# Will this change to a Trainium2 kernel pass its check?

The kernel runs 3 model parts in a row (bitnet, griffin, tinyllama) on the 8 cores of one Trainium2 chip. It is written with Tile and Bass and kept as a source tree under src/, which a build step joins into one file. The check builds it, runs it in the instruction-level simulator with the race detector on, and compares the outputs with a reference. The source before the change passes.

## The change

~~~diff
--- a/src/common/exchange.py
+++ b/src/common/exchange.py
@@ -28,6 +28,14 @@
         return sent
     def gather(self, every, mine, after=None):
         return self.send(every, mine, "R p f -> S p R f", after)
+    def scatter(self, every, mine, after=None):
+        sem = self.free.pop(0)
+        inc = self.cc.remote_dma_broadcast_einops(every, mine, remote_sem=sem, rearrange="R p S f -> S p R f")
+        if after is not None:
+            wait_for(self.tc, self.cc.last_trigger, after, "the landing bytes are free")
+        sent = self.cc.last_trigger
+        self.cc.wait_inc(sem, inc, acquire=[every])
+        return sent
     def stack(self, every, mine, after=None):
         return self.send(every, mine, "R p f -> S (R p) f", after)
 
--- a/src/griffin/down.py
+++ b/src/griffin/down.py
@@ -1,22 +1,29 @@
 from src.common.dims import ALU, CORES, P
 from src.common.matmul import Sum, Turns
-from src.griffin.config import FF_BLOCKS, T, TH, slot, tokens
-from src.griffin.up import hidden, landing
-def run(k, h, ready):
+from src.griffin.config import FF_BLOCKS, OWN_H, T, TH, slot, tokens
+from src.griffin.up import hidden
+def landing(k, h):
+    return k.ex.view("ex_a", OWN_H, 4096 + h * CORES * OWN_H)
+def project(k, h):
     nc, ar = k.nc, k.ar
-    hid = landing(k, h)
-    ps = [ar.bank(f"g_down{h}", j, (P, TH), k.f32) for j in range(2)]
-    sums = [Sum(nc, p[:], CORES * FF_BLOCKS) for p in ps]
-    def part(i, j):
-        return [(ar.sb("g_wd")[:, FF_BLOCKS * r + i, j * P : j * P + P], hid[:, r, hidden(i)]) for r in range(CORES)]
-    for blocks in ((0, 1), (2, 3)):
-        for j in range(2):
-            for i in blocks:
-                sums[j].add(part(i, j))
-            if 3 in blocks:
-                y, x2 = ar.sb("g_y")[:, j * T : j * T + T][:, tokens(h)], ar.sb("g_x2")[:, slot(h)][:, j * TH : (j + 1) * TH]
-                nc.vector.tensor_tensor(y, ps[j][:], x2, ALU.add)
-                ready(k, j)
+    hid, mine = ar.sb(f"g_hid{h}"), ar.sb(f"g_part{h}")
+    for n in range(4):
+        ps = ar.bank(f"g_down{h}", n, (P, 4, TH), k.f32)
+        for i in range(4):
+            at = (4 * n + i) * P
+            Sum(nc, ps[:, i, :], FF_BLOCKS).add([(ar.sb("g_wd")[:, c, at : at + P], hid[:, hidden(c)]) for c in range(FF_BLOCKS)])
+        (nc.scalar.copy if n % 2 else nc.vector.tensor_copy)(mine[:, 2 * n : 2 * n + 2, :], ps[:].rearrange("p (s j) t -> p s (j t)", j=2))
+    k.marks[f"y1_{h}"] = k.ex.scatter(landing(k, h), mine[:])
+def collect(k, h, ready):
+    nc, ar = k.nc, k.ar
+    got = landing(k, h)
+    for j in range(2):
+        at = slice(j * TH, (j + 1) * TH)
+        ps = ar.bank("g_sum", 2 * h + j, (P, TH), k.f32)
+        Sum(nc, ps[:], CORES).add([(ar.sb("ident")[:], got[:, r, at]) for r in range(CORES)])
+        y = ar.sb("g_y")[:, j * T : j * T + T][:, tokens(h)]
+        nc.vector.tensor_tensor(y, ps[:], ar.sb("g_x2")[:, slot(h)][:, at], ALU.add)
+        ready(k, j)
 def rows(k, h):
     ar = k.ar
     ps = Turns(k.nc, ar, "g_rows").bank((P, 2 * P))
--- a/src/griffin/plan.py
+++ b/src/griffin/plan.py
@@ -1,7 +1,7 @@
 from src.common.arena import Item
 from src.common.dims import BF, CORES, F32, P
 from src.common.stages import B_DOWN, B_UP, G_DOWN, G_GATE, G_OUT, G_PROJ, G_UP, T_OUT
-from src.griffin.config import CHUNKS, FF_BLOCKS, FF_OWN, OWN, T, TAPS, TH
+from src.griffin.config import CHUNKS, D, FF_BLOCKS, FF_OWN, OWN, OWN_H, T, TAPS, TH
 ITEMS = [
     Item("g_wu", (P, CHUNKS, 256), BF, B_UP, G_PROJ),
     Item("g_wy", (P, CHUNKS, 256), BF, B_UP, G_PROJ),
@@ -10,7 +10,7 @@
     Item("g_wo", (P, CHUNKS, 256), BF, B_UP, G_OUT),
     Item("g_wg", (P, CHUNKS, FF_OWN), BF, B_DOWN, G_UP),
     Item("g_wm", (P, CHUNKS, FF_OWN), BF, B_DOWN, G_UP),
-    Item("g_wd", (P, CORES * FF_BLOCKS, 256), BF, B_DOWN, G_DOWN),
+    Item("g_wd", (P, FF_BLOCKS, D), BF, B_DOWN, G_DOWN),
     Item("g_col", (P, 32), F32, B_DOWN, G_DOWN),
     Item("g_xg", (P, OWN), BF, B_DOWN, G_PROJ),
     Item("g_sq", (P, OWN), BF, B_DOWN, G_OUT),
@@ -29,6 +29,8 @@
     Item("g_mix", (P, OWN), BF, G_GATE, G_OUT),
     Item("g_x2", (P, OWN), F32, G_OUT, G_DOWN),
     Item("g_x2g", (P, OWN), BF, G_OUT, G_UP),
+    Item("g_part0", (P, CORES, OWN_H), BF, G_UP, G_DOWN),
+    Item("g_part1", (P, CORES, OWN_H), BF, G_UP, G_DOWN),
     Item("g_hid0", (P, FF_BLOCKS * TH), BF, G_UP, G_DOWN),
     Item("g_hid1", (P, FF_BLOCKS * TH), BF, G_UP, G_DOWN),
     Item("g_y", (P, OWN), BF, G_DOWN, T_OUT),
@@ -37,6 +39,6 @@
 BANKS = {
     "g_stat": (5,), "g_conv": (5, 1), "g_proj0": (0, 1, 2, 3), "g_proj1": (4, 6, 7, 0),
     "g_gates0": (0, 1, 6, 7), "g_gates1": (2, 3, 4, 0), "g_out0": (1, 6), "g_out1": (2, 3),
-    "g_up0": (0, 1, 2, 3), "g_up1": (4, 6, 7, 0), "g_down0": (1, 2), "g_down1": (3, 5), "g_rows": (4,),
+    "g_up0": (0, 1, 2, 3), "g_up1": (4, 6, 7, 0), "g_down0": (1, 2), "g_down1": (3, 5), "g_sum": (0, 4, 6, 7), "g_rows": (4,),
 }
 
--- a/src/griffin/up.py
+++ b/src/griffin/up.py
@@ -4,8 +4,6 @@
 from src.griffin.proj import landed, sums
 def hidden(j):
     return slice(j * TH, (j + 1) * TH)
-def landing(k, h):
-    return k.ex.view("ex_a", FF_BLOCKS * TH) if h else k.ex.view("ex_b", FF_BLOCKS * TH, 4096)
 def run(k, h):
     ar, held = k.ar, []
     acts = landed(k.ex.view("ex_b", OWN), h)
@@ -25,7 +23,4 @@
         act = op("act", lambda e: e.activation(t[0][:], t[0][:], ACT.Gelu_apprx_tanh), gate)
         op("dve", lambda e: e.tensor_tensor(hid[:, hidden(j)], t[0][:], t[1][:], ALU.mult), up, act)
     k.chain.run([*t, rstd, hid, *ps], body)
-    if j % 2:
-        at = slice(hidden(j - 1).start, hidden(j).stop)
-        k.marks["hidb"] = k.ex.gather(landing(k, h)[:, :, at], hid[:, at])
 
--- a/src/main.py
+++ b/src/main.py
@@ -19,7 +19,8 @@
 def input_shard_spec():
     return {
         **{f"bitnet_w_{w}": (None, EIGHT) for w in ("k", "v", "gate", "up")},
-        **{f"griffin_{w}": (None, EIGHT) for w in ("taps", "w_y", "w_u", "w_r", "w_i", "w_o", "w_mgate", "w_mup", "w_mdown")},
+        **{f"griffin_{w}": (None, EIGHT) for w in ("taps", "w_y", "w_u", "w_r", "w_i", "w_o", "w_mgate", "w_mup")},
+        "griffin_w_mdown": (EIGHT, None),
         **{f"griffin_{v}": (EIGHT,) for v in ("g_a", "b_y", "b_u", "rate", "b_r", "b_i", "b_o", "g_m")},
         "tinyllama_g_a": (EIGHT,),
         "tinyllama_w_o": (None, EIGHT),
--- a/src/schedule.py
+++ b/src/schedule.py
@@ -73,7 +73,7 @@
     tables_of_all(k)
     down.run(k, enter.ready)
     k.nc.scalar.preload_act_table(ACT.Gelu_apprx_tanh)
-    consts.warm(k.nc, k.ar, "warm0", 12)
+    consts.warm(k.nc, k.ar, "warm0", 8)
 def griffin(k):
     for h in range(2):
         proj.run(k, h)
@@ -83,20 +83,20 @@
         gates.run(k, h)
     k.stream.run("g_wm", "g_wd", after="g_0")
     for h in range(2):
-        cache.turn_keys(k, range(4 * h, 4 * h + 4))
         if h == 0:
             consts.warm(k.nc, k.ar, "warm0", 10)
         g_out.run(k, h)
-    cache.turn_keys(k, range(8, 12))
+    cache.turn_keys(k)
     k.stream.run("t_wk1", "t_wv", "t_wq", "t_v", after="x2b_0")
     down.rows(k)
     down.send(k)
     for h in range(2):
         g_up.run(k, h)
+        g_down.project(k, h)
     t_load.double_keys(k)
-    g_down.run(k, 0, lambda k, j: None)
+    g_down.collect(k, 0, lambda k, j: None)
     g_down.rows(k, 0)
-    g_down.run(k, 1, t_enter.ready)
+    g_down.collect(k, 1, t_enter.ready)
     k.stream.run("t_wo", after="y1")
     k.sinks[0].store(k.outs[0])
     k.nc.scalar.preload_act_table(ACT.Exp)
~~~

## Review

No result has been printed yet. The diff replaces a gathered down projection with partial sums, a scatter and a collect. This look asks how src/common/exchange.py chooses semaphores, views and waits.

~~~text
$ cat -n src/common/exchange.py | sed -n '1,80p'
1	from src.common.arena import Item
2	from src.common.dims import BF, CORES, F32, GROUPS, P
3	from src.common.order import wait_for
4	from src.common.stages import LAST, LOAD
5	SENDS = 40
6	BUFFERS = {"ex_a": (P, 9216, BF), "ex_b": (P, 9216, BF), "ex_t": (48, 2560, BF), "ex_p0": (CORES, 320, F32), "ex_p1": (CORES, 512, F32)}
7	ITEMS = [Item(n, (p, c), t, LOAD, LAST) for n, (p, c, t) in BUFFERS.items()]
8	class Exchange:
9	    def __init__(self, tc, stack, arena):
10	        self.tc, self.scope, self.ar = tc, stack, arena
11	        self.bufs = [arena.sb(n)[:] for n in BUFFERS]
12	    def claim(self, buf):
13	        self.bufs.append(buf)
14	    def open(self):
15	        self.cc = self.scope.enter_context(self.tc.collective(replica_groups=GROUPS, shared_outs=self.bufs, sems=SENDS))
16	        self.free = list(self.cc.sems)
17	    def view(self, name, width, at=0, rows=None):
18	        buf = self.ar.sb(name)
19	        n = buf.shape[0] if rows is None else rows
20	        return buf[:n, at : at + CORES * width].rearrange("p (r f) -> p r f", r=CORES)
21	    def send(self, every, mine, pattern, after=None):
22	        sem = self.free.pop(0)
23	        inc = self.cc.remote_dma_broadcast_einops(every, mine, remote_sem=sem, repeat=pattern)
24	        if after is not None:
25	            wait_for(self.tc, self.cc.last_trigger, after, "the landing bytes are free")
26	        sent = self.cc.last_trigger
27	        self.cc.wait_inc(sem, inc, acquire=[every])
28	        return sent
29	    def gather(self, every, mine, after=None):
30	        return self.send(every, mine, "R p f -> S p R f", after)
31	    def stack(self, every, mine, after=None):
32	        return self.send(every, mine, "R p f -> S (R p) f", after)
~~~

Each send takes a fresh semaphore, and the view starts at the given offset for 8*width columns of 9216 in ex_a. Other views of ex_a share its fixed buffer with the new landing. This look asks which lines of src/ use these buffers, the marks and the sends.

~~~text
$ grep -rnE 'ex_a|ex_b|marks|\.gather\(|\.stack\(|\.send\(|hidb|\.claim\(' src
src/griffin/gates.py:12:    sums(k, f"g_gates{h}", blocks, landed(k.ex.view("ex_b", OWN, 4096), h), leave)
src/griffin/gates.py:37:        k.marks[f"g_{h}"] = k.ex.gather(k.ex.view("ex_a", OWN)[:, :, slot(h)], mine)
src/griffin/down.py:30:    k.sinks[1].send(pieces)
src/griffin/proj.py:16:    every = k.ex.view("ex_b", OWN)
src/griffin/proj.py:57:    k.marks[f"u_{h}"] = k.ex.gather(k.ex.view("ex_b", OWN, 4096)[:, :, slot(h)], mine)
src/griffin/enter.py:14:    k.ex.stack(ar.sb("ex_p1")[:, at], part)
src/griffin/enter.py:15:    k.marks["y0"] = k.ex.gather(k.ex.view("ex_b", OWN)[:, :, at], ar.sb("g_xg")[:, at])
src/griffin/up.py:8:    return k.ex.view("ex_a", FF_BLOCKS * TH) if h else k.ex.view("ex_b", FF_BLOCKS * TH, 4096)
src/griffin/up.py:11:    acts = landed(k.ex.view("ex_b", OWN), h)
src/griffin/up.py:30:        k.marks["hidb"] = k.ex.gather(landing(k, h)[:, :, at], hid[:, at])
src/griffin/out.py:16:            k.marks[f"x2b_{h}"] = k.ex.gather(k.ex.view("ex_b", OWN)[:, :, slot(h)], mine)
src/griffin/out.py:19:    sums(k, f"g_out{h}", blocks, landed(k.ex.view("ex_a", OWN), h), leave)
src/griffin/out.py:22:    k.ex.stack(ar.sb("ex_p0")[:, tokens(h)], part)
src/schedule.py:93:    down.send(k)
src/schedule.py:107:    g_down.send(k)
src/common/rank0.py:15:        k.ex.claim(self.rows[:, :])
src/common/rank0.py:33:                wait_for(k.tc, copy, k.marks[after], "the exchange goes first")
src/common/kit.py:22:        self.marks = {}
src/common/stream.py:33:            wait_for(tc, section, self.k.marks[after], "the exchange goes first")
src/common/exchange.py:6:BUFFERS = {"ex_a": (P, 9216, BF), "ex_b": (P, 9216, BF), "ex_t": (48, 2560, BF), "ex_p0": (CORES, 320, F32), "ex_p1": (CORES, 512, F32)}
src/common/exchange.py:30:        return self.send(every, mine, "R p f -> S p R f", after)
src/common/exchange.py:32:        return self.send(every, mine, "R p f -> S (R p) f", after)
src/tinyllama/enter.py:12:        k.marks["y1"] = k.ex.gather(k.ex.view("ex_b", 2 * B), ar.sb("t_xg")[:].rearrange("p j b -> p (j b)"))
src/tinyllama/enter.py:15:        k.ex.stack(ar.sb("ex_p1")[:, :B], ar.sb("t_part")[:])
src/tinyllama/enter.py:19:    every = k.ex.view("ex_b", 2 * B).rearrange("p r (j b) -> p (r j) b", j=2)
src/tinyllama/out.py:7:    k.ex.gather(k.ex.view("ex_b", 4 * NB, MIX_AT), k.ar.sb("t_mixT")[:].rearrange("p m b -> p (m b)"))
src/tinyllama/out.py:10:    mix = k.ex.view("ex_b", 4 * NB, MIX_AT)
src/tinyllama/out.py:18:    k.ex.gather(k.ex.view("ex_b", 2 * B, OUT_AT), y[:].rearrange("p j b -> p (j b)"))
src/tinyllama/out.py:21:    got = k.ex.view("ex_b", 2 * B, OUT_AT)
src/bitnet/down.py:8:    hid, tail = k.ex.view("ex_a", FF_BLOCKS * T), k.ex.view("ex_t", T, rows=FF_TAIL)
src/bitnet/down.py:48:    k.sinks[0].send(pieces)
src/bitnet/up.py:27:    acts = moving(k.ex.view("ex_b", OWN))
src/bitnet/up.py:28:    landing = k.ex.view("ex_a", FF_BLOCKS * T)
src/bitnet/up.py:48:    k.ex.gather(k.ex.view("ex_t", T, rows=FF_TAIL), ar.sb("b_hidt")[:])
src/bitnet/up.py:52:    k.marks[f"hid_{j}"] = k.ex.gather(landing[:, :, j * T : (j + 1) * T], hid)
src/bitnet/attend.py:73:            k.marks["mix"] = k.ex.gather(k.ex.view("ex_a", OWN)[:, :, PARTS[j]], k.ar.sb("b_mix")[:, PARTS[j]])
src/bitnet/qkv.py:13:    k.marks["kv"] = k.ex.gather(k.ex.view("ex_b", 6 * KV_OWN), own[:].rearrange("p b n -> p (b n)"))
src/bitnet/qkv.py:16:    got = k.ex.view("ex_b", 6 * KV_OWN).rearrange("p r (b s n) -> p b r s n", b=3, s=2)
src/bitnet/out.py:11:    every = k.ex.view("ex_a", OWN)
src/bitnet/out.py:13:    landing = k.ex.view("ex_b", OWN)
(42 lines in all)
~~~

The diff relies on Item lifetimes and ar.bank for its memory. This look asks how src/common/arena.py places items and banks.

~~~text
$ cat -n src/common/arena.py | sed -n '1,80p'
1	from dataclasses import dataclass
2	from src.common.dims import row_bytes
3	SBUF_BYTES = 206 * 1024
4	BANK_BYTES = 2048
5	BANKS = 8
6	ALIGN = 64
7	@dataclass(frozen=True)
8	class Item:
9	    name: str
10	    shape: tuple
11	    dtype: object
12	    first: int
13	    last: int
14	    copies: int = 1
15	    def one(self):
16	        return -(-row_bytes(self.shape, self.dtype) // ALIGN) * ALIGN
17	    def bytes(self):
18	        return self.one() * self.copies
19	def pack(items):
20	    placed, offsets = [], {}
21	    for it in sorted(items, key=lambda i: (-i.bytes(), i.first, i.name)):
22	        live = sorted((o, o + n) for o, n, a, b in placed if a <= it.last and it.first <= b)
23	        at = 0
24	        for lo, hi in live:
25	            if lo - at >= it.bytes():
26	                break
27	            at = max(at, hi)
28	        assert at + it.bytes() <= SBUF_BYTES, f"arena: no room for {it.name} at {at}, {it.bytes()} bytes"
29	        assert it.name not in offsets, f"arena: {it.name} is listed twice"
30	        offsets[it.name] = at
31	        placed.append((at, it.bytes(), it.first, it.last))
32	    return offsets
33	class Arena:
34	    def __init__(self, tc, stack, items, banks):
35	        self.items = {it.name: it for it in items}
36	        self.offsets = pack(items)
37	        self.pool = stack.enter_context(tc.sbuf_pool(name="arena", bufs=1))
38	        self.banks = stack.enter_context(tc.psum_pool(name="banks", bufs=1))
39	        self.plan = banks
40	        self.tiles, self.turn, self.made = {}, {}, 0
41	    def _tile(self, it, copy):
42	        self.made += 1
43	        tag = f"{it.name}_{self.made}"
44	        return self.pool.tile(list(it.shape), it.dtype, name=tag, tag=tag, offset=self.offsets[it.name] + copy * it.one())
45	    def sb(self, name):
46	        if name not in self.tiles:
47	            self.tiles[name] = self._tile(self.items[name], 0)
48	        return self.tiles[name]
49	    def next(self, name):
50	        it = self.items[name]
51	        n = self.turn.get(name, 0)
52	        self.turn[name] = n + 1
53	        return self._tile(it, n % it.copies)
54	    def bank(self, name, i, shape, dtype):
55	        k = self.plan[name][i % len(self.plan[name])]
56	        assert k * BANK_BYTES + row_bytes(shape, dtype) <= BANKS * BANK_BYTES, shape
57	        self.made += 1
58	        tag = f"bank{k}_{self.made}"
59	        return self.banks.tile(list(shape), dtype, name=tag, tag=tag, offset=k * BANK_BYTES)
~~~

The source marks y1 in src/tinyllama/enter.py line 12, and pack places items by stage lifetimes while tiles are pinned by offset. This look asks for the schedule order in griffin.

~~~text
$ cat -n src/schedule.py | sed -n '77,150p'
77	def griffin(k):
78	    for h in range(2):
79	        proj.run(k, h)
80	    k.nc.scalar.preload_act_table(ACT.Exp)
81	    k.stream.run("t_k", "g_wg", after="u_1")
82	    for h in range(2):
83	        gates.run(k, h)
84	    k.stream.run("g_wm", "g_wd", after="g_0")
85	    for h in range(2):
86	        cache.turn_keys(k, range(4 * h, 4 * h + 4))
87	        if h == 0:
88	            consts.warm(k.nc, k.ar, "warm0", 10)
89	        g_out.run(k, h)
90	    cache.turn_keys(k, range(8, 12))
91	    k.stream.run("t_wk1", "t_wv", "t_wq", "t_v", after="x2b_0")
92	    down.rows(k)
93	    down.send(k)
94	    for h in range(2):
95	        g_up.run(k, h)
96	    t_load.double_keys(k)
97	    g_down.run(k, 0, lambda k, j: None)
98	    g_down.rows(k, 0)
99	    g_down.run(k, 1, t_enter.ready)
100	    k.stream.run("t_wo", after="y1")
101	    k.sinks[0].store(k.outs[0])
102	    k.nc.scalar.preload_act_table(ACT.Exp)
103	def tinyllama(k):
104	    consts.warm(k.nc, k.ar, "warm7", 10)
105	    t_enter.mine(k)
106	    g_down.rows(k, 1)
107	    g_down.send(k)
108	    t_enter.rstd(k)
109	    t_qkv.queries(k)
110	    t_qkv.keys(k)
111	    t_qkv.values(k)
112	    k.sinks[1].store(k.outs[1])
113	    t_attend.run(k)
114	    t_out.send_mix(k)
115	    consts.warm(k.nc, k.ar, "warm7", 8)
116	    t_out.project(k)
117	    t_out.finish(k)
118	def run(k):
119	    with k.tc.manual_schedule():
120	        bitnet(k)
121	        griffin(k)
122	        tinyllama(k)
~~~

The landing offset is 4096 + h*CORES*OWN_H. This look asks which values OWN_H, T, D, FF_BLOCKS and the stages have in src/.

~~~text
$ grep -rnE 'OWN_H|^(T|TH|D|OWN|FF_BLOCKS|FF_OWN|CHUNKS|P|CORES|TAPS|B)\b.*=|^def (slot|tokens)|^ +return slice|= range\(|LAST|T_LOAD' src
src/main.py:10:from src.common.stages import LAST
src/main.py:32:        arena = Arena(tc, stack, consts.items(LAST) + EXCHANGE + BITNET + GRIFFIN + TINYLLAMA, {**WARM, **b_banks, **g_banks, **t_banks})
src/griffin/config.py:1:T, D = 256, 2048
src/griffin/config.py:3:CHUNKS = D // 128
src/griffin/config.py:4:OWN = 2 * T
src/griffin/config.py:5:OWN_H = 2 * TH
src/griffin/config.py:7:TAPS = 4
src/griffin/config.py:9:FF_OWN = 512
src/griffin/config.py:10:FF_BLOCKS = FF_OWN // 128
src/griffin/config.py:11:def tokens(h):
src/griffin/config.py:12:    return slice(h * TH, (h + 1) * TH)
src/griffin/config.py:13:def slot(h):
src/griffin/config.py:14:    return slice(h * OWN_H, (h + 1) * OWN_H)
src/griffin/up.py:6:    return slice(j * TH, (j + 1) * TH)
src/common/stages.py:1:LOAD, B_IN, B_KV, B_Q, B_ATTN, B_OUT, B_UP, B_DOWN, G_PROJ, G_GATE, G_OUT, G_UP, G_DOWN, T_QKV, T_ATTN, T_OUT = range(16)
src/common/stages.py:2:LAST = T_OUT
src/common/dims.py:2:CORES = 8
src/common/dims.py:4:P = 128
src/common/consts.py:38:        return slice(self.n - n - self.first, self.n - self.first)
src/common/exchange.py:4:from src.common.stages import LAST, LOAD
src/common/exchange.py:7:ITEMS = [Item(n, (p, c), t, LOAD, LAST) for n, (p, c, t) in BUFFERS.items()]
src/tinyllama/config.py:1:B, D = 48, 2048
src/tinyllama/config.py:2:CHUNKS = D // 128
src/bitnet/config.py:1:T, D = 320, 2560
src/bitnet/config.py:2:CHUNKS = D // 128
src/bitnet/config.py:7:OWN = 2 * T + HALF_T
src/bitnet/config.py:10:FF_OWN = FF // 8
src/bitnet/config.py:11:FF_BLOCKS = FF_OWN // 128
~~~

The change leaves the weight loader out of the diff although g_wd changes its shape. This look asks which lines of src/ load or use g_wd, turn_keys and double_keys, or the mdown input.

~~~text
$ grep -rnE 'g_wd|mdown|turn_keys|double_keys|"ident"|warm0|g_rows|g_down|g_sum' src
src/main.py:22:        **{f"griffin_{w}": (None, EIGHT) for w in ("taps", "w_y", "w_u", "w_r", "w_i", "w_o", "w_mgate", "w_mup", "w_mdown")},
src/griffin/down.py:8:    ps = [ar.bank(f"g_down{h}", j, (P, TH), k.f32) for j in range(2)]
src/griffin/down.py:11:        return [(ar.sb("g_wd")[:, FF_BLOCKS * r + i, j * P : j * P + P], hid[:, r, hidden(i)]) for r in range(CORES)]
src/griffin/down.py:22:    ps = Turns(k.nc, ar, "g_rows").bank((P, 2 * P))
src/griffin/down.py:24:        k.nc.tensor.transpose(ps[:, j * P : j * P + P], ar.sb("g_y")[:, j * T + h * P : j * T + h * P + P], ar.sb("ident")[:])
src/griffin/proj.py:48:            k.nc.vector.tensor_scalar(k.ar.sb("g_diag")[:, i, j, :], k.ar.sb("ident")[:], tap, None, ALU.mult)
src/griffin/plan.py:13:    Item("g_wd", (P, CORES * FF_BLOCKS, 256), BF, B_DOWN, G_DOWN),
src/griffin/plan.py:40:    "g_up0": (0, 1, 2, 3), "g_up1": (4, 6, 7, 0), "g_down0": (1, 2), "g_down1": (3, 5), "g_rows": (4,),
src/griffin/load.py:4:WEIGHTS = {"wu": "u", "wy": "y", "wr": "r", "wi": "i", "wo": "o", "wg": "mgate", "wm": "mup", "wd": "mdown"}
src/schedule.py:5:from src.griffin import down as g_down
src/schedule.py:58:    qkv.turn_keys(k)
src/schedule.py:76:    consts.warm(k.nc, k.ar, "warm0", 12)
src/schedule.py:84:    k.stream.run("g_wm", "g_wd", after="g_0")
src/schedule.py:86:        cache.turn_keys(k, range(4 * h, 4 * h + 4))
src/schedule.py:88:            consts.warm(k.nc, k.ar, "warm0", 10)
src/schedule.py:90:    cache.turn_keys(k, range(8, 12))
src/schedule.py:96:    t_load.double_keys(k)
src/schedule.py:97:    g_down.run(k, 0, lambda k, j: None)
src/schedule.py:98:    g_down.rows(k, 0)
src/schedule.py:99:    g_down.run(k, 1, t_enter.ready)
src/schedule.py:106:    g_down.rows(k, 1)
src/schedule.py:107:    g_down.send(k)
src/common/consts.py:4:BANKS = {"warm0": (0,), "warm4": (4,), "warm7": (7,)}
src/common/consts.py:7:        Item("ident", (P, P), BF, 0, last),
src/common/consts.py:28:    nc.vector.tensor_copy(ar.sb("ident")[:], ar.sb("ident32")[:])
src/common/consts.py:53:        self.nc.tensor.transpose(ps[:, :n], self.ar.sb(rows)[:n, :], self.ar.sb("ident")[:n, :n])
src/common/matmul.py:21:        self.nc.tensor.transpose(out, block, self.ar.sb("ident")[:m, :m])
src/tinyllama/cache.py:4:def turn_keys(k, pairs=range(PAIRS)):
src/tinyllama/attend.py:15:    nc.tensor.matmul(s[:rows, S:], ar.sb("ident")[:rows, :rows], ar.sb("t_maskn")[:rows, rb, :], start=False, stop=True)
src/tinyllama/attend.py:61:        nc.tensor.transpose(ps[:, P * rb : P * rb + rows], ar.sb("t_mix")[:rows, rb, :], ar.sb("ident")[:rows, :rows])
src/tinyllama/load.py:15:def double_keys(k):
src/tinyllama/out.py:27:            nc.tensor.transpose(ps[:, i * P : i * P + P], block, ar.sb("ident")[:])
src/bitnet/norm_in.py:10:    xT, ident = ar.sb("b_xT"), ar.sb("ident")
src/bitnet/norm_in.py:38:                nc.tensor.transpose(ps[64 * h : 64 * h + 64, a : a + m], ar.sb("b_rope")[:m, i, b, :], ar.sb("ident")[:m, :m])
src/bitnet/attend.py:28:        nc.tensor.matmul(self.s[:m, at : at + rows.shape[1]], ar.sb("ident")[:m, :m], rows, start=False, stop=True)
src/bitnet/attend.py:43:            nc.tensor.transpose(ps[:w, c, :m], p[:m, a : a + w], ar.sb("ident")[:m, :m])
src/bitnet/qkv.py:24:def turn_keys(k):
src/bitnet/qkv.py:38:            nc.tensor.transpose(ps[:, a : a + m], out[:m, b, g, :], ar.sb("ident")[:m, :m])
~~~

FF_BLOCKS is 4 and OWN_H is 2*TH; src/griffin/load.py line 4 maps wd to mdown. This look asks how load.py slices g_wd.

~~~text
$ cat -n src/griffin/load.py | sed -n '1,50p'
1	from src.common.dims import P
2	from src.griffin.config import TAPS
3	COLUMNS = ("g_a", "b_y", "b_u", "rate", "b_r", "b_i", "b_o", "g_m")
4	WEIGHTS = {"wu": "u", "wy": "y", "wr": "r", "wi": "i", "wo": "o", "wg": "mgate", "wm": "mup", "wd": "mdown"}
5	def weight(name):
6	    return lambda k, t: [(t[:], k.ins[name].rearrange("(k p) n -> p k n", p=P))]
7	LOADS = {f"g_{item}": weight(f"griffin_w_{name}") for item, name in WEIGHTS.items()}
8	def columns(k):
9	    for name in COLUMNS:
10	        k.cols.add("g_" + name, k.ins["griffin_" + name].rearrange("(j p) -> j p", p=P))
11	    k.cols.add("g_taps", k.ins["griffin_taps"].rearrange("t (j p) -> (t j) p", p=P))
12	    assert TAPS == 4
~~~

The weight loader reads any multiple of 128 rows as (k p), so 512 rows of width 2048 fit g_wd. The change calls cache.turn_keys once for the default range after both g_out runs. This look asks which banks and tiles src/tinyllama/cache.py uses.

~~~text
$ cat -n src/tinyllama/cache.py | sed -n '1,50p'
1	from src.common.matmul import Turns
2	from src.common.dims import P
3	from src.tinyllama.config import E, PAIRS, S, SC
4	def turn_keys(k, pairs=range(PAIRS)):
5	    ar = k.ar
6	    turns = Turns(k.nc, ar, "t_cache")
7	    for i in pairs:
8	        ps = turns.bank((P, S))
9	        for o in range(2):
10	            for c in range(SC):
11	                turns.turn(ps[o * E : o * E + E, c * P : c * P + P], ar.sb("t_k")[:, 2 * i + o, c * E : c * E + E])
12	        turns.leave(ar.sb("t_kT")[:, i, :], ps[:])
~~~

This look asks how src/griffin/up.py writes hid, since project reads it at once.

~~~text
$ cat -n src/griffin/up.py | sed -n '1,45p'
1	from src.common.dims import ACT, ALU
2	from src.griffin.config import FF_BLOCKS, OWN, TH
3	from src.griffin.out import rstd_spread, rstd_sum
4	from src.griffin.proj import landed, sums
5	def hidden(j):
6	    return slice(j * TH, (j + 1) * TH)
7	def landing(k, h):
8	    return k.ex.view("ex_a", FF_BLOCKS * TH) if h else k.ex.view("ex_b", FF_BLOCKS * TH, 4096)
9	def run(k, h):
10	    ar, held = k.ar, []
11	    acts = landed(k.ex.view("ex_b", OWN), h)
12	    for j in range(FF_BLOCKS):
13	        sums(k, f"g_up{h}", [(ar.sb(w), j) for w in ("g_wg", "g_wm")], acts, lambda i, ps: held.append(ps), 2 * j)
14	        if j == 0:
15	            rstd_sum(k, h)
16	            continue
17	        if j == 1:
18	            rstd_spread(k, h)
19	            pair(k, h, 0, held[:2])
20	        pair(k, h, j, held[-2:])
21	def pair(k, h, j, ps):
22	    t, rstd, hid = [k.ar.next("g_tmp") for _ in range(2)], k.ar.sb(f"g_rstd{h}"), k.ar.sb(f"g_hid{h}")
23	    def body(op):
24	        gate, up = (op("dve", lambda e, i=i: e.tensor_tensor(t[i][:], ps[i][:], rstd[:], ALU.mult)) for i in range(2))
25	        act = op("act", lambda e: e.activation(t[0][:], t[0][:], ACT.Gelu_apprx_tanh), gate)
26	        op("dve", lambda e: e.tensor_tensor(hid[:, hidden(j)], t[0][:], t[1][:], ALU.mult), up, act)
27	    k.chain.run([*t, rstd, hid, *ps], body)
28	    if j % 2:
29	        at = slice(hidden(j - 1).start, hidden(j).stop)
30	        k.marks["hidb"] = k.ex.gather(landing(k, h)[:, :, at], hid[:, at])
~~~

Four accumulation groups now share one PSUM bank. This look asks what docs/ says on the start flag, accumulation and zero regions in a bank.

~~~text
$ grep -rnE 'start=|zero region|accumulat.*bank|pending|dead.*writ|write block|512.byte|512 B' docs
(library or docs, not printed)
~~~

In docs/trainium-docs/memories/02-psum.md, line 14 puts the zero region at the whole 2 KiB bank on the quadrants that the matmul writes, and line 169 says that the simulator's group check lets one group be open per bank and quadrant, closed by stop=True; the groups of project are closed one after another. Scatter is the first use of an indexed source in the printed lines, with R and S split. This look asks which rearrange patterns and checks lib/concourse states for the broadcast.

~~~text
$ grep -rnE 'rearrange="[^"]*S|"R p S|S p R|rearrange.*(all-to-all|scatter|sender|rank)|must be the (first|outer)' lib/concourse
(library or docs, not printed)
~~~

For rearrange, integration.py line 6970 sends with the pattern R S e to S R e, the scatter's axis swap. A weight load can be chained behind a send by a mark. This look asks what src/common/stream.py waits on and in which queue, and how it splits a tile of the new g_wd shape.

~~~text
$ cat -n src/common/stream.py | sed -n '1,60p'
1	from src.common.order import wait_for
2	RING = {"big": 6, "small": 12}
3	ROWS = 512
4	def cut(out, in_):
5	    rows = 1
6	    for d in out.shape[:-1]:
7	        rows *= d
8	    if rows <= ROWS or len(out.shape) < 3:
9	        return [(out, in_)]
10	    step, n = max(1, ROWS // (rows // out.shape[1])), out.shape[1]
11	    return [(out[:, a : min(a + step, n)], in_[:, a : min(a + step, n)]) for a in range(0, n, step)]
12	class Stream:
13	    def __init__(self, k, loads):
14	        self.k, self.loads, self.fine = k, loads, False
15	        self.sems = {q: [k.tc.alloc_semaphore(f"{q}{i}", fresh=True) for i in range(n)] for q, n in RING.items()}
16	        self.turn = dict.fromkeys(RING, 0)
17	    def run(self, *items, after=None, queue="big"):
18	        for item in items:
19	            self._load(item, after, queue)
20	            after = None
21	    def _load(self, item, after, queue):
22	        tc, tile = self.k.tc, self.k.ar.sb(item)
23	        pieces = self.loads[item](self.k, tile)
24	        if self.fine:
25	            pieces = [piece for pair in pieces for piece in cut(*pair)]
26	        engine = tc.nc.sync if queue == "big" else tc.nc.scalar
27	        sem = self.sems[queue][self.turn[queue] % RING[queue]]
28	        self.turn[queue] += 1
29	        with tc.tile_critical(done={(sem, 16 * len(pieces)): [tile[:]]}) as section:
30	            for out, in_ in pieces:
31	                engine.dma_start(out=out, in_=in_).then_inc(sem, 16)
32	        if after is not None:
33	            wait_for(tc, section, self.k.marks[after], "the exchange goes first")
~~~

stream.py gives six semaphores in turn: by schedule order t_wq takes t_k's and t_v takes g_wg's. The moved turn_keys no longer precedes x2b_0. Y1 goes after both collects. The rule for a semaphore used twice was not read; that hazard stays open.

## Verdict

1. Down projection becomes local partial sums, a scatter into ex_a and an eight-way sum; g_wd is split by rows (load.py line 6 fits it), turn_keys moves behind g_out.
2. Landings: ex_a columns 4096 to 8192 of 9216 (TH 128); the g gathers end at 8*512=4096. Bitnet down reads ex_a, but each core's later x2b sends, which up.py line 11 consumes, likely follow those reads.
3. y1 into ex_b: the sender has summed every core's partials, each following that core's g_up matmuls.
4. Arrivals: exchange.py pops a fresh slot and wait_inc acquires the landing. integration.py line 6970 uses the same axis swap.
5. PSUM: 4*128*4=2048 bytes, one bank; groups close in turn, which 02-psum.md allows.
6. SBUF: g_wd keeps 16384 bytes; two parts add 8192 in G_UP to G_DOWN. The packing was not computed in full: open, likely fits.
7. Heaviest risk: t_wq takes t_k's semaphore (six in turn), and x2b_0 no longer implies that PE waited for t_k. Before the change t_v likewise took g_wg's semaphore, with g_wg read only later in up.py line 13, and that passed. Tile likely orders the reuse; the rule was not read, so it stays open.
8. Bf16 rounding of the partials is likely within tolerance; this too is open. Weighed together: passes.

Forecast: passes.

## The check

~~~text
tile_stack_bitnet_griffin_tinyllama.py: 45 modules, 1673 lines
Relative error of output 0 in the simulator: 5.188e-03
Relative error of output 1 in the simulator: 6.729e-03
Relative error of output 2 in the simulator: 6.807e-03
1 passed
~~~

## What the pass rests on

The check passed with errors 5.188e-03, 6.729e-03 and 6.807e-03, so the forecast verdict held, though the packing, the reuse rule and the rounding were not shown. This run asks whether the arrival wait named by acquire in scatter orders collect's reads after the partial sums.

The acquire=[every] of scatter in src/common/exchange.py makes collect in src/griffin/down.py read the landing only once the partial sums of the other cores have arrived. The patch acquires the second half of every core's 256 columns, the j=1 half. The tensor engine reads the j=0 half first, so those matmuls against ident lose the arrival wait, and no line read supplies another. The remote writes into ex_a and the local reads of them should then be unordered.

~~~diff
--- a/src/common/exchange.py
+++ b/src/common/exchange.py
@@ -31,6 +31,7 @@
     def scatter(self, every, mine, after=None):
         sem = self.free.pop(0)
         inc = self.cc.remote_dma_broadcast_einops(every, mine, remote_sem=sem, rearrange="R p S f -> S p R f")
+        every = every[:, :, every.shape[2] // 2 :]
         if after is not None:
             wait_for(self.tc, self.cc.last_trigger, after, "the landing bytes are free")
         sent = self.cc.last_trigger
~~~

Data race: the build should succeed, and the race detector likely raises RaceCondition on ex_a between a remote DMA write of the scatter and a tensor engine matmul of collect with j=0.

~~~text
tile_stack_bitnet_griffin_tinyllama.py: 45 modules, 1674 lines
E   concourse.bass_interp.WorkerRaceCondition: Worker process crashed during simulation: 1 (exit code 1), 2 (exit code 1), 3 (exit code 1), 4 (exit code 1), 5 (exit code 1), 6 (exit code 1), 7 (exit code 1), 8 (exit code 1)
E   Worker 1 raised bass_rust.RaceCondition: Multi-core race on ex_a_1_100: prior op issued by core 0, current op issued by core 0 (detected on core 0)
E   READ(ex_a_1_100) without proper synchronization with prior op WRITE(ex_a_1_100) that updates collective_25_88 to 2, but this READ only waited on collective_25_88 >= 0.
E   Prior Instruction I-3078 :  PL RemoteDMABroadcastHostgenTriggerAnt wait:S[Activation_88]>=83 out=[dt.bfloat16@ex_a_1_100_set+4096:[[9216, 128], [1, 2048]]] in=[dt.bfloat16@g_part0_288_3005_set:[[2048, 128], [1, 2048]]] contiguous_bytes=512 remote_sem=147 remote_sem_name=collective_25_88 local_sem_update=SyncUpdate(sync_type='semaphore', id=174, ant_name='DMAHOSTGEN2_88', update_mode='sem-add-imm', update_value=16, update_reg=None) src_stride_d=512 src_stride_i=262144 src_stride_j=0 dst_stride_s=512 dst_stride_i=262144 dst_stride_j=0 dim_i=128 dim_j=1 dst_shared=False cce=0 cce_dtype=0 replica_group_size=8 port_peer_only=False  layer=timed_kernel
E   Current Instruction I-3356 :  PE Matmult wait:S[DMAHOSTGEN2_88]>=128 out=[dt.float32@bank0_319_3355_set:[[128, 128], [1, 128]]] in=[dt.bfloat16@ex_a_1_100_set+4096:[[9216, 128], [1, 128]], dt.bfloat16@ident_10_125_set:[[128, 128], [1, 128]]] start_tensor_calc=True stop_tensor_calc=False tile_size=(128, 128) tile_position=(0, 0) ldweights=False  layer=timed_kernel
E   Prior WRITE AP: PhysicalAccessPattern(ap=[[9216, 128], [1, 256]], offset=4096, dtype=dt.bfloat16, dynamic_ap_info=None, memref='ex_a_1_100', memsetref='ex_a_1_100_set', shape_register=None, bass_ap=None)
E   Current READ AP: PhysicalAccessPattern(ap=[[9216, 128], [1, 128]], offset=4096, dtype=dt.bfloat16, dynamic_ap_info=None, memref='ex_a_1_100', memsetref='ex_a_1_100_set', shape_register=None, bass_ap=None)
E   Shadow view of prior WRITE:1889
E   Shadow view of current READ:1910
E   Prior Instruction Traceback:
E     File "test_sim_stack_bitnet_griffin_tinyllama.py", line 1161, in test_tile_stack_bitnet_griffin_tinyllama
E       _rtest()
E     File "test_sim_stack_bitnet_griffin_tinyllama.py", line 867, in test_tile_stack_bitnet_griffin_tinyllama
E       _ret = tile_stack_bitnet_griffin_tinyllama_kernel(tc, ins, outs)
E     File "src/main.py:34, in tile_stack_bitnet_griffin_tinyllama_kernel
E       schedule__run(common_kit__Kit(tc, stack, ins, outs, arena, {**bitnet_load__LOADS, **griffin_load__LOADS, **tinyllama_load__LOADS}))
E     File "src/schedule.py:121, in schedule__run
E       schedule__griffin(k)
E     File "src/schedule.py:95, in schedule__griffin
E       griffin_down__project(k, h)
E     File "src/griffin/down.py:16, in griffin_down__project
E       k.marks[f"y1_{h}"] = k.ex.scatter(griffin_down__landing(k, h), mine[:])
E     File "src/common/exchange.py:33, in scatter
E       inc = self.cc.remote_dma_broadcast_einops(every, mine, remote_sem=sem, rearrange="R p S f -> S p R f")
E     File "concourse/tile.py", line 989, in remote_dma_broadcast_einops
E     File "concourse/bass.py", line 830, in remote_dma_broadcast_einops
E   Current Instruction Traceback:
E     File "test_sim_stack_bitnet_griffin_tinyllama.py", line 1161, in test_tile_stack_bitnet_griffin_tinyllama
E       _rtest()
E     File "test_sim_stack_bitnet_griffin_tinyllama.py", line 867, in test_tile_stack_bitnet_griffin_tinyllama
E       _ret = tile_stack_bitnet_griffin_tinyllama_kernel(tc, ins, outs)
E     File "src/main.py:34, in tile_stack_bitnet_griffin_tinyllama_kernel
E       schedule__run(common_kit__Kit(tc, stack, ins, outs, arena, {**bitnet_load__LOADS, **griffin_load__LOADS, **tinyllama_load__LOADS}))
E     File "src/schedule.py:121, in schedule__run
E       schedule__griffin(k)
E     File "src/schedule.py:97, in schedule__griffin
E       griffin_down__collect(k, 0, lambda k, j: None)
E     File "src/griffin/down.py:23, in griffin_down__collect
...
E     File "src/common/matmul.py:7, in add
E       self.nc.tensor.matmul(self.out, lhsT, rhs, start=self.done == 0, stop=self.done == self.n - 1)
E   caused by RuntimeError: in instruction I-3356: OpDebugInfo(OpDebugInfoData { op_name: None, tensorizer_id: None, filename: Some("tile_stack_bitnet_griffin_tinyllama.py"), lineno: Some(603), bass_funcname: Some("common_matmul__Sum.add"), kernel_name: Some("test_tile_stack_bitnet_griffin_tinyllama:timed_kernel"), 
E   (The other workers' errors are in this exception's `raised`, and on stderr.)
1 failed
~~~

## Why

In src/common/exchange.py, scatter takes a fresh semaphore and its wait_inc names the whole landing in acquire=[every], so the matmuls of collect in src/griffin/down.py read ex_a after the partial sums have arrived. With acquire cut to the second half of each core's columns, the detector raised RaceCondition: the scatter of g_part0 wrote ex_a from column 4096, and the PE matmul I-3356 read there having waited on collective_25_88 only to >= 0, where the write updates it to 2. That run isolates this wait alone; the SBUF packing, the reuse of t_k's stream semaphore by t_wq and the bf16 rounding passed but were not isolated. In these runs, reads of a landing held where acquire named all of it, and failed where they touched a half that it left out.

Read before the verdict: src/common/exchange.py:1-80, src/common/arena.py:1-80, src/schedule.py:77-150, src/griffin/load.py:1-50, src/tinyllama/cache.py:1-50, src/griffin/up.py:1-45, src/common/stream.py:1-60.
